# Will this change to a Trainium2 kernel pass its check?

The kernel runs 3 model parts in a row (beit, dsv2, gptneo) on the 8 cores of one Trainium2 chip. It is written with Tile and Bass and kept as a source tree under src/, which a build step joins into one file. The check builds it, runs it in the instruction-level simulator with the race detector on, and compares the outputs with a reference. The source before the change passes.

## The change

~~~diff
--- a/src/beit/attention.py
+++ b/src/beit/attention.py
@@ -6,7 +6,7 @@
 from src.common.softmax import attend
 ACT = mybir.ActivationFunctionType
 SCORES = (0, 1, 2, 6)
-def run(nc, arena, c, t, s, at):
+def run(nc, arena, c, t, s, at, more):
     bv = first_column("beit_b_v")
     own = (slice(0, 64), slice(64, 128))
     for n in (NUMBER["beit.hank0"], NUMBER["beit.hank1"]):
@@ -22,6 +22,8 @@
         q = slice(i * 128, (i + 1) * 128)
         if i == 0:
             nc.tensor.wait_ge(s.act, of_v[1])
+        if i == 3:
+            more()
         for r in range(4):
             for h in range(2):
                 mm = nc.tensor.matmul(arena.banks[4][own[h], q], t.v[:, r, own[h]], t.pt[:, h, r, q], start=r == 0, stop=r == 3)
--- a/src/beit/stages.py
+++ b/src/beit/stages.py
@@ -49,29 +49,30 @@
     with tc.tile_critical(name="beit_in", done=done):
         sp = k.load(done, "beit.wo", "beit.wo")
         sp = stream.own(nc, s, done, dsv2_loads.own_tiles(k.d, k.ins, k.on_sp), k.d.wkvo, sp)
-        k.load(done, "beit.bor", "dsv2.wqr", sp)
+        k.load(done, "beit.bor", "dsv2.wg0", sp)
         warm(nc, arena, c, 5, 12)
         at = norm_in.run(nc, arena, c, t, s)
         done.update({(s.dve, at[2] - 1): [c.cols_a[:]], (s.dve, at[2]): [c.cols_b[:]]})
         at = qkv.run(nc, arena, c, t, s, at)
-        at = mix.run(nc, arena, c, t, s, at)
-        settle(done, s, at, [t.x, t.h, t.hT, t.stats, t.aggr, t.small, t.wq, t.wk, t.wv, t.qT, t.kT, t.v, t.p, t.pt, t.mixT, t.hank,
+        at = mix.run(nc, arena, c, t, s, at, lambda: routing.gates(nc, arena, c, k.d, s))
+        settle(done, s, at, [k.d.grow, t.x, t.h, t.hT, t.stats, t.aggr, t.small, t.wq, t.wk, t.wv, t.qT, t.kT, t.v, t.p, t.pt, t.mixT, t.hank,
                              t.gb, c.eye, c.flip, c.ones, c.first, c.rows_a, c.rows_b, c.eps6, *arena.banks])
 def feed_forward(k):
     nc, tc, arena, c, s, t = k.nc, k.tc, k.arena, k.c, k.s, k.b
     land = [t.mixr, *mlp.landing(t), t.yall0, t.yall1, t.yall2, t.yall3, *dsv2.landing(k), k.d.rall, k.d.wkv]
     with tc.collective(replica_groups=EVERY, shared_outs=[x[:] for x in land], sems=15) as cc:
         scatter(cc, 0, t.mixr[:], t.mixT[:], "R p (S c) -> S p R c")
-        dsv2.route(k)
+        dsv2.count(k)
         own_rows(k)
         vectors(k)
         dsv2.columns(k)
+        dsv2.rank(k)
         dsv2.fold_query(k)
         done = {}
         with tc.tile_critical(name="beit_out", done=done):
             stream.behind(nc, t.mixr[:])
             k.load(done, "beit.wup", "beit.wdn")
-            warm(nc, arena, c, 6, 10)
+            warm(nc, arena, c, 6, 3)
             at = out_proj.project(nc, arena, c, t, s)
             warm(nc, arena, c, 6, 12)
             at = out_proj.norm(nc, arena, c, t, s, at)
@@ -88,7 +89,7 @@
         with tc.tile_critical(name="beit_mlp", done=done):
             nc.scalar.preload_act_table_set("gelu_apprx_tanh_and_others")
             stream.behind(nc, t.hall0[:])
-            k.load(done, "dsv2.sg1", "dsv2.wg2")
+            k.load(done, "dsv2.wg1", "dsv2.wg1")
             warm(nc, arena, c, 6, 1)
             at = mlp.up(nc, arena, c, t, s)
             done[(s.pe, at[0])] = [t.wup[:], *[x[:] for x in mlp.landing(t)]]
--- a/src/common/order.py
+++ b/src/common/order.py
@@ -1,10 +1,10 @@
 ORDER = (
     "beit.x0", "beit.x1", "beit.x2", "beit.x3", "beit.wq", "beit.wk", "beit.wv", "beit.hank0", "beit.hank1",
-    "beit.wo", "beit.bor", "beit.lsr", "dsv2.cos", "dsv2.sin", "dsv2.grow", "dsv2.lift", "dsv2.wqr",
+    "beit.wo", "beit.bor", "beit.lsr", "dsv2.cos", "dsv2.sin", "dsv2.grow", "dsv2.lift", "dsv2.wqr", "dsv2.sg1", "dsv2.wg0",
     "beit.wup", "beit.wdn",
-    "dsv2.sg1", "dsv2.wg2",
+    "dsv2.wg1",
     "gptneo.k0", "gptneo.k1", "dsv2.wo", "dsv2.su1",
-    "dsv2.wu1", "dsv2.wg1", "dsv2.wg0", "dsv2.wu0", "dsv2.wu4", "dsv2.wd0", "dsv2.wd1", "dsv2.wd2", "dsv2.wd3",
+    "dsv2.wu0", "dsv2.wu1", "dsv2.wg2", "dsv2.wu2", "dsv2.wd0", "dsv2.wd1", "dsv2.wd2", "dsv2.wd3",
     "gptneo.wq", "gptneo.wk", "gptneo.wv",
     "gptneo.v0", "gptneo.v1", "gptneo.wo",
 )
--- a/src/dsv2/config.py
+++ b/src/dsv2/config.py
@@ -1,6 +1,6 @@
 SCALE = 0.093819419
 HID_TILES = [128] * 6 + [112]
 TILES = 5, 4, 3, 0, 1, 2
-SPLIT = {"g": (("0", 0, 256), ("2", 256, 384), ("1", 384, 704)), "u": (("0", 0, 128), ("4", 128, 384), ("1", 384, 704))}
+SPLIT = {"g": (0, 3, 9, 16), "u": (0, 6, 11, 16)}
 PARTS = slice(0, 256), slice(256, 384)
 
--- a/src/dsv2/experts.py
+++ b/src/dsv2/experts.py
@@ -6,7 +6,7 @@
 ACT = mybir.ActivationFunctionType
 BANKS = {5: (0, 1), 4: (2, 3), 3: (4, 5), 0: (0, 1), 1: (2, 3), 2: (4, 5)}
 TURNED, SPREAD = 6, 7
-NEEDS = {5: ("wg1", "wu1"), 0: ("wg0", "wu0"), 1: ("wu4",), 2: ("wg2",)}
+NEEDS = {0: ("wg0", "wu0"), 3: ("wg1",), 6: ("wu1",), 9: ("wg2",), 11: ("wu2",)}
 def landed(t):
     return t.x0, t.x1, t.x2, t.x3
 def piece(t, a, m):
@@ -42,14 +42,15 @@
         inv_root(nc, self.s, self.h.at["act"], t.rstc[:], out, self.c.eps6[:], 1.0 / 2048)
         self.h.at["act"] += 2
         self.of["root",] = self.s.act, self.h.at["act"]
-    def rows(self, a, m, bank, on_act, free=()):
-        nc, t, tp = self.nc, self.t, self.arena.bank16(bank)
-        x, root = piece(t, a, m), t.rstc[:, a:a + 1]
+    def turn_rows(self, a, m, bank, *free):
+        nc, tp, x = self.nc, self.arena.bank16(bank), piece(self.t, a, m)
         self.wait(nc.tensor, *free)
         for r in range(8):
             last = nc.tensor.transpose(tp[:, r * 128:r * 128 + 128], x[:, r, :], self.c.eye[:])
         self.mark("pe", last, "turned", a, m)
-        dst, src = t.xr[:, a, :, m, :], tp.rearrange("p (r f) -> p r f", r=8)
+    def rows(self, a, m, bank, on_act):
+        nc, t, root = self.nc, self.t, self.t.rstc[:, a:a + 1]
+        dst, src = t.xr[:, a, :, m, :], self.arena.bank16(bank).rearrange("p (r f) -> p r f", r=8)
         engine = nc.scalar if on_act else nc.vector
         self.wait(engine, ("turned", a, m), ("root",))
         if on_act:
@@ -94,7 +95,6 @@
     def products(self, j, n):
         nc, i = self.nc, TILES.index(j)
         if n == 0:
-            arrived(nc.tensor, self.s, *("dsv2." + name for name in NEEDS.get(j, ())))
             self.wait(nc.tensor, *((("hs", x) for x in TILES[:i] if BANKS[x] == BANKS[j]) if i > 2 else [("xs", 14), ("xs", 15)]))
         for k in range(16):
             mm = self.product(j, n, k)
@@ -133,21 +133,25 @@
         for m in range(2):
             for a in range(2):
                 self.shared(a, m)
+        units = list(zip(range(4, 8), ((0, 0), (1, 0), (0, 1), (1, 1))))
+        for bank, (a, m) in units:
+            self.turn_rows(a, m, bank)
         self.roots()
         nc.scalar.preload_act_table_set("silu_and_others")
-        for bank, (a, m) in enumerate(((0, 0), (1, 0), (0, 1), (1, 1))):
-            self.rows(a, m, 4 + bank, bank == 1)
+        for bank, (a, m) in units:
+            self.rows(a, m, bank, bank == 5)
         for a in range(2):
             self.product_shared(a)
         for m in range(2):
-            self.rows(2, m, 4 + m, m == 1, [("xr", m, 0)])
+            self.turn_rows(2, m, 4 + m, ("xr", m, 0))
+            self.rows(2, m, 4 + m, m == 1)
             self.shared(2, m)
-        arrived(nc.tensor, s, *("dsv2." + name for name in NEEDS[5]))
         for k in range(4):
             self.selected(k)
         self.product_shared(2)
         for k in range(16):
             self.wait(nc.tensor, ("xs", k))
+            arrived(nc.tensor, s, *("dsv2." + name for name in NEEDS.get(k, ())))
             if k == 0:
                 self.wait(nc.tensor, *(("hids", a) for a in range(3)), ("root",))
             for j in TILES[0:2]:
--- a/src/dsv2/loads.py
+++ b/src/dsv2/loads.py
@@ -8,8 +8,8 @@
            "dsv2.wo": (t.wo[:], tiles(ins["dsv2_w_o"][:, :]), t.wo)}
     for w, name, a, b in ((t.wg, "g", "dsv2_w_gate", "dsv2_w_sg"), (t.wu, "u", "dsv2_w_up", "dsv2_w_su")):
         expert = tiles(ins[a][0, :, :])
-        for part, first, last in SPLIT[name]:
-            out[f"dsv2.w{name}{part}"] = (w[:, :, first:last], expert[:, :, first:last], w)
+        for part, (first, last) in enumerate(zip(SPLIT[name], SPLIT[name][1:])):
+            out[f"dsv2.w{name}{part}"] = (w[:, first:last, 0:704], expert[:, first:last, :], w)
         out[f"dsv2.s{name}1"] = (w[:, :, 704:880], tiles(ins[b][:, :]), w)
     down, shared = ins["dsv2_w_down"], ins["dsv2_w_sd"]
     out["dsv2.wd0"] = (t.wd[:, 0:5, :], tiles(down[0, 0:640, :]), t.wd)
--- a/src/dsv2/plan.py
+++ b/src/dsv2/plan.py
@@ -25,7 +25,7 @@
     "dsv2.st": ("const", 6528, [128, 384], BF16),
     "dsv2.sel": ("const", 4736, [128, 3, 128], BF16),
     "dsv2.lane": ("up", 0, [128, 1], F32),
-    "dsv2.most": ("up", 32, [128, 1], F32),
+    "dsv2.most": ("up", 32, [128, 4], F32),
     "dsv2.count": ("up", 64, [128, 1], I32),
     "dsv2.some": ("up", 6144, [128, 384], F32),
     "dsv2.rank": ("up", 7680, [128, 384], F32),
--- a/src/dsv2/routing.py
+++ b/src/dsv2/routing.py
@@ -5,23 +5,27 @@
 LEAST = 32
 def constants(nc, t):
     nc.gpsimd.iota(t.lane[:], [[0, 1]], base=1, channel_multiplier=1, allow_small_or_imprecise_dtypes=True)
-def rank(nc, arena, c, t, s):
-    gates = arena.bank(1, 384)
+def gates(nc, arena, c, t, s):
     landed(nc.tensor, s, "dsv2.grow")
-    nc.tensor.matmul(gates, c.ones[0:1, :], t.grow[:], start=True, stop=True).then_inc(s.pe, 1)
-    nc.vector.wait_ge(s.pe, 1)
-    nc.vector.tensor_scalar(t.some[:], gates, 0.0, None, ALU.not_equal).then_inc(s.dve, 1)
-    nc.vector.wait_ge(s.dve, 1)
+    nc.tensor.matmul(arena.bank(1, 384), c.ones[0:1, :], t.grow[:], start=True, stop=True)
+def count(nc, arena, t, s):
+    for a in range(3):
+        tokens = slice(a * 128, a * 128 + 128)
+        nc.vector.tensor_scalar(t.some[:, tokens], arena.bank(1, 384)[:, tokens], 0.0, None, ALU.not_equal, ALU.add,
+                                accum_out=t.most[:, a:a + 1]).then_inc(s.dve, 1)
+    nc.vector.wait_ge(s.dve, 3)
+    nc.vector.tensor_reduce(t.most[:, 3:4], t.most[:, 0:3], mybir.AxisListType.X, ALU.max).then_inc(s.dve, 1)
+    nc.vector.wait_ge(s.dve, 4)
+    nc.vector.tensor_scalar(t.count[:], t.most[:, 3:4], float(LEAST), None, ALU.max).then_inc(s.dve, 1)
+    return 0, 0, 5, 0
+def rank(nc, arena, t, s):
     for a in range(3):
         tile = t.some[:, a * 128:a * 128 + 128]
         nc.vector.tensor_tensor_scan(t.rank[:, a * 128:a * 128 + 128], tile, tile, 0.0, ALU.add, ALU.max).then_inc(s.dve, 1)
-    nc.vector.wait_ge(s.dve, 4)
-    nc.vector.tensor_reduce(t.most[:], t.rank[:, 127:384:128], mybir.AxisListType.X, ALU.max).then_inc(s.dve, 1)
-    nc.vector.wait_ge(s.dve, 5)
-    nc.vector.tensor_scalar(t.count[:], t.most[:], float(LEAST), None, ALU.max).then_inc(s.dve, 1)
+    nc.vector.tensor_copy(t.gates[:], arena.bank(1, 384)).then_inc(s.dve, 1)
+    nc.vector.wait_ge(s.dve, 3)
     nc.vector.scalar_tensor_tensor(t.st[:], t.rank[:], t.lane[:], t.some[:], ALU.is_equal, ALU.mult).then_inc(s.dve, 1)
-    nc.vector.tensor_copy(t.gates[:], gates).then_inc(s.dve, 1)
-    return 1, 0, 8, 0
+    return 0, 0, 5, 0
 def columns(nc, t, s):
     n = nc.tensor.value_load(t.count[0:1, 0:1], min_val=LEAST, max_val=128)
     one, three = nc.tensor.shape_register(0), nc.tensor.shape_register(1)
--- a/src/dsv2/start.py
+++ b/src/dsv2/start.py
@@ -16,11 +16,16 @@
     with k.tc.tile_critical(name="dsv2_fold_q", done=done):
         at = weights.fold_query(k.nc, k.c, t, s)
         settle(done, s, at, [t.half, t.wqr, t.wqc, k.c.cols_b])
-def route(k):
+def count(k):
     s, t, done = k.s, k.d, {}
-    with k.tc.tile_critical(name="dsv2_route", done=done):
-        at = routing.rank(k.nc, k.arena, k.c, t, s)
-        settle(done, s, at, [t.grow, t.some, t.rank, t.most, t.lane, t.count, t.gates, t.st, k.c.ones, k.arena.banks[1]])
+    with k.tc.tile_critical(name="dsv2_count", done=done):
+        at = routing.count(k.nc, k.arena, t, s)
+        settle(done, s, at, [t.some, t.most, t.count, k.arena.banks[1]])
+def rank(k):
+    s, t, done = k.s, k.d, {}
+    with k.tc.tile_critical(name="dsv2_rank", done=done):
+        at = routing.rank(k.nc, k.arena, t, s)
+        settle(done, s, at, [t.some, t.rank, t.lane, t.gates, t.st, k.arena.banks[1]])
 def columns(k):
     s, done = k.s, {}
     with k.tc.tile_critical(name="dsv2_columns", done=done):
~~~

## Review

The diff moves the gates matmul into the beit_in critical section of src/beit/stages.py and passes k.d and routing to it. What does src/beit/stages.py import, which tiles does each section's done map cover, and which loads stand before and after the moved work?

~~~text
$ cat -n src/beit/stages.py | sed -n '1,80p'
1	from src.beit import attention as mix
2	from src.beit import finish, loads, mlp, norm_in, out_proj, qkv
3	from src.common import consts, stream
4	from src.common.exchange import EVERY, gather, scatter
5	from src.common.sems import settle
6	from src.common.warm import warm
7	from src.dsv2 import loads as dsv2_loads
8	from src.dsv2 import routing
9	from src.dsv2 import start as dsv2
10	def flat(x):
11	    return x[:].rearrange("p r k c -> p r (k c)")
12	def start(k):
13	    nc, c, s, t, d = k.nc, k.c, k.s, k.b, k.d
14	    nc.scalar.preload_act_table_set("natural_log_exp_and_others")
15	    done = {}
16	    with k.tc.tile_critical(name="loads_in", done=done):
17	        consts.load_first(nc, c, s, k.ins)
18	        k.load(done, "beit.x0", "beit.hank1")
19	        consts.load_columns(nc, c, s, k.ins)
20	        k.on_sp = nc.sync.partition_id()
21	        nc.sync.nop().then_inc(s.sp, 1)
22	        nc.scalar.nop().then_inc(s.act, 1)
23	        done.update({(s.sp, 10): [c.rows_a[:], c.rows_b[:]], (s.act, 1): [c.first[:]]})
24	    with k.tc.tile_critical(name="pid_dve", done={(s.dve, 1): []}):
25	        k.on_dve = nc.vector.partition_id()
26	        nc.vector.nop().then_inc(s.dve, 1)
27	    consts.build(nc, c)
28	    routing.constants(nc, d)
29	    done = {}
30	    with k.tc.tile_critical(name="own", done=done):
31	        out_proj.choose(nc, c, t, s, k.on_dve)
32	        dsv2.choose(k)
33	        done.update({(s.dve, 2): [t.sel[:], c.eye[:]], (s.dve, 4): [d.mine[:]]})
34	def vectors(k):
35	    arena, c, s, t, done = k.arena, k.c, k.s, k.b, {}
36	    with k.tc.tile_critical(name="beit_vec", done=done):
37	        at = out_proj.vectors(k.nc, arena, c, t, s)
38	        settle(done, s, at, [t.lsa, t.lsr, t.bls, c.cols_a, c.ones, arena.banks[3]])
39	def own_rows(k):
40	    nc, s, t, done = k.nc, k.s, k.b, {}
41	    with k.tc.tile_critical(name="beit_own", done=done):
42	        out_proj.own_rows(nc, k.arena, t).then_inc(s.pe, 1)
43	        k.pid = nc.gpsimd.partition_id()
44	        nc.gpsimd.nop().then_inc(s.pool, 1)
45	        done.update({(s.pe, 1): [t.sel[:], t.x[:], k.arena.banks[5][:]], (s.pool, 1): []})
46	def attention(k):
47	    nc, tc, arena, c, s, t = k.nc, k.tc, k.arena, k.c, k.s, k.b
48	    done = {}
49	    with tc.tile_critical(name="beit_in", done=done):
50	        sp = k.load(done, "beit.wo", "beit.wo")
51	        sp = stream.own(nc, s, done, dsv2_loads.own_tiles(k.d, k.ins, k.on_sp), k.d.wkvo, sp)
52	        k.load(done, "beit.bor", "dsv2.wqr", sp)
53	        warm(nc, arena, c, 5, 12)
54	        at = norm_in.run(nc, arena, c, t, s)
55	        done.update({(s.dve, at[2] - 1): [c.cols_a[:]], (s.dve, at[2]): [c.cols_b[:]]})
56	        at = qkv.run(nc, arena, c, t, s, at)
57	        at = mix.run(nc, arena, c, t, s, at)
58	        settle(done, s, at, [t.x, t.h, t.hT, t.stats, t.aggr, t.small, t.wq, t.wk, t.wv, t.qT, t.kT, t.v, t.p, t.pt, t.mixT, t.hank,
59	                             t.gb, c.eye, c.flip, c.ones, c.first, c.rows_a, c.rows_b, c.eps6, *arena.banks])
60	def feed_forward(k):
61	    nc, tc, arena, c, s, t = k.nc, k.tc, k.arena, k.c, k.s, k.b
62	    land = [t.mixr, *mlp.landing(t), t.yall0, t.yall1, t.yall2, t.yall3, *dsv2.landing(k), k.d.rall, k.d.wkv]
63	    with tc.collective(replica_groups=EVERY, shared_outs=[x[:] for x in land], sems=15) as cc:
64	        scatter(cc, 0, t.mixr[:], t.mixT[:], "R p (S c) -> S p R c")
65	        dsv2.route(k)
66	        own_rows(k)
67	        vectors(k)
68	        dsv2.columns(k)
69	        dsv2.fold_query(k)
70	        done = {}
71	        with tc.tile_critical(name="beit_out", done=done):
72	            stream.behind(nc, t.mixr[:])
73	            k.load(done, "beit.wup", "beit.wdn")
74	            warm(nc, arena, c, 6, 10)
75	            at = out_proj.project(nc, arena, c, t, s)
76	            warm(nc, arena, c, 6, 12)
77	            at = out_proj.norm(nc, arena, c, t, s, at)
78	            done.update({(s.act, at[1] - 1): [t.hs0[:]], (s.dve, at[2] - 1): [t.hs1[:]], (s.act, at[1]): [t.hs2[:]], (s.dve, at[2]): [t.hs3[:]]})
79	            at = out_proj.turn_residual(nc, arena, c, t, s, at)
80	            settle(done, s, at, [t.mixr, t.wo, t.lsa, t.bor, t.x1, t.stats, t.aggr, t.small, t.hn, t.x1bT, t.bls, c.eye, c.eye32, c.halves, c.ones,
~~~

src/beit/stages.py lines 50 to 59 showed the loads before the moved work and the tiles settled after it. The diff moves load names in the order. Which lines in src/ place, load, wait for or count the renamed weights and the stream?

~~~text
$ grep -rnE 'k\.load\(|def load|ORDER|NEEDS|arrived|landed\(|def (behind|own|settle)|wqr|grow|\bsg1|SPLIT|wkvo' src
src/gptneo/loads.py:3:def loads(t, ins):
src/schedule.py:23:    def load(self, done, first, last, at=0):
src/common/stream.py:1:from src.common.order import NUMBER, ORDER
src/common/stream.py:6:        dst, src, tensor = loads[ORDER[n]]
src/common/stream.py:13:def landed(engine, s, *names):
src/common/stream.py:16:def behind(nc, x):
src/common/stream.py:18:def own(nc, s, done, pairs, tensor, at):
src/common/order.py:1:ORDER = (
src/common/order.py:3:    "beit.wo", "beit.bor", "beit.lsr", "dsv2.cos", "dsv2.sin", "dsv2.grow", "dsv2.lift", "dsv2.wqr",
src/common/order.py:5:    "dsv2.sg1", "dsv2.wg2",
src/common/order.py:11:NUMBER = {name: n for n, name in enumerate(ORDER)}
src/common/consts.py:48:def load_columns(nc, c, s, ins):
src/common/consts.py:54:def load_first(nc, c, s, ins):
src/common/sems.py:9:def settle(done, s, at, tensors):
src/beit/stages.py:18:        k.load(done, "beit.x0", "beit.hank1")
src/beit/stages.py:39:def own_rows(k):
src/beit/stages.py:50:        sp = k.load(done, "beit.wo", "beit.wo")
src/beit/stages.py:51:        sp = stream.own(nc, s, done, dsv2_loads.own_tiles(k.d, k.ins, k.on_sp), k.d.wkvo, sp)
src/beit/stages.py:52:        k.load(done, "beit.bor", "dsv2.wqr", sp)
src/beit/stages.py:73:            k.load(done, "beit.wup", "beit.wdn")
src/beit/stages.py:91:            k.load(done, "dsv2.sg1", "dsv2.wg2")
src/beit/out_proj.py:20:def own_rows(nc, arena, t):
src/beit/loads.py:8:def loads(t, ins):
src/dsv2/stages.py:19:            k.load(done, "gptneo.k0", "dsv2.su1")
src/dsv2/stages.py:49:    with tc.collective(replica_groups=EVERY, shared_outs=[x[:] for x in (*hidden.landed(t), t.ssall)], sems=5) as cc:
src/dsv2/stages.py:57:        for n, (dst, src) in enumerate(zip(hidden.landed(t), out_proj.sent(t))):
src/dsv2/stages.py:73:        k.load(done, "dsv2.wu1", "gptneo.wv")
src/dsv2/stages.py:77:        settle(done, s, h.last(), [*hidden.landed(t), t.xr, t.xs, t.ssall, t.rstc, t.gates, t.st, t.sel, t.sils, t.hids, t.sil, t.hs, t.hT, t.hid, t.hid6,
src/dsv2/stages.py:82:    land = [*landed(t), t.y16all, t.y1all0, t.y1all1, t.y1all2, t.y1all3, g.oall]
src/dsv2/stages.py:98:            k.load(done, "gptneo.v0", "gptneo.wo")
src/dsv2/stages.py:109:    scatter(cc, 1 + n, landed(t)[n][:], src[:] if n > 1 else src[:].rearrange("p (s c) -> p s c", s=8))
src/dsv2/stages.py:110:def landed(t):
src/dsv2/down.py:32:            landed(nc.tensor, self.s, "dsv2.wd0", "dsv2.wd1", "dsv2.wd2", "dsv2.wd3")
src/dsv2/experts.py:3:from src.common.stream import landed as arrived
src/dsv2/experts.py:9:NEEDS = {5: ("wg1", "wu1"), 0: ("wg0", "wu0"), 1: ("wu4",), 2: ("wg2",)}
src/dsv2/experts.py:10:def landed(t):
src/dsv2/experts.py:15:    return landed(t)[2 * part + m][:, :, at:at + 128]
src/dsv2/experts.py:97:            arrived(nc.tensor, self.s, *("dsv2." + name for name in NEEDS.get(j, ())))
src/dsv2/experts.py:132:        arrived(nc.tensor, s, "dsv2.sg1", "dsv2.su1")
src/dsv2/experts.py:145:        arrived(nc.tensor, s, *("dsv2." + name for name in NEEDS[5]))
(63 lines in all)
~~~

src/dsv2/stages.py line 73 loads from dsv2.wu1 to gptneo.wv, the diff has no hunk for that file, and its new order sets dsv2.wu0 before dsv2.wu1. src/common/stream.py uses ORDER at line 6. How does it turn a load range into transfers, what semaphore and count does each transfer raise, and what does landed wait for?

~~~text
$ cat -n src/common/stream.py | sed -n '1,40p'
1	from src.common.order import NUMBER, ORDER
2	from src.common.sems import RING
3	def issue(nc, s, loads, done, first, last, at=0):
4	    numbers = range(NUMBER[first], NUMBER[last] + 1)
5	    for i, n in enumerate(numbers):
6	        dst, src, tensor = loads[ORDER[n]]
7	        if n >= RING:
8	            nc.sync.wait_ge(s.ring[n % RING], 16 * (n // RING))
9	        nc.sync.dma_start(dst, src).then_inc(s.ring[n % RING], 16)
10	        nc.sync.nop().then_inc(s.sp, 1)
11	        done[(s.sp, at + i + 1)] = [tensor[:]]
12	    return at + len(numbers)
13	def landed(engine, s, *names):
14	    for name in names:
15	        engine.wait_ge(s.ring[NUMBER[name] % RING], 16 * (NUMBER[name] // RING + 1))
16	def behind(nc, x):
17	    nc.sync.keepalive_nop([nc.sync.lower_ap(x)])
18	def own(nc, s, done, pairs, tensor, at):
19	    for dst, src in pairs:
20	        nc.sync.dma_start(dst, src).then_inc(s.own, 16)
21	    nc.sync.nop().then_inc(s.sp, 1)
22	    done[(s.sp, at + 1)] = [tensor[:]]
23	    return at + 1
~~~

The diff's order puts dsv2.wu0 just before dsv2.wu1, while the grep printed a load from dsv2.wu1 at line 73 of src/dsv2/stages.py. Which ranges does that file load, in which section, and which tiles does each section settle?

~~~text
$ cat -n src/dsv2/stages.py | sed -n '1,80p'
1	from contextlib import contextmanager
2	from src.beit import stages as beit
3	from src.common import stream
4	from src.common.counts import Counts, finish
5	from src.common.exchange import EVERY, gather, scatter
6	from src.common.sems import settle
7	from src.common.warm import warm
8	from src.dsv2 import attention as mix
9	from src.dsv2.start import landing
10	from src.dsv2.config import PARTS
11	from src.dsv2 import down as out_sums, experts as hidden, finish as total, latents, lift, out_proj, query
12	from src.gptneo import stages as gptneo
13	def attention(k):
14	    nc, tc, arena, c, s, t = k.nc, k.tc, k.arena, k.c, k.s, k.d
15	    with tc.collective(replica_groups=EVERY, shared_outs=[x[:] for x in (t.lat, t.mix0, t.mix1, t.mix2, t.mix3)], sems=5) as cc:
16	        done = {}
17	        with tc.tile_critical(name="dsv2_entry", done=done):
18	            nc.sync.wait_ge(s.pe, 5)
19	            k.load(done, "gptneo.k0", "dsv2.su1")
20	            warm(nc, arena, c, 1, 3)
21	            at = latents.norm(nc, arena, c, t, s)
22	            query.piece(nc, arena, t, 0)
23	            query.piece(nc, arena, t, 1)
24	            at = latents.turn(nc, arena, c, t, s, at)
25	            done[(s.dve, at[2])] = [t.lsrc[:], arena.banks[0][:], arena.banks[7][:]]
26	            query.piece(nc, arena, t, 2)
27	            at = query.roots(nc, arena, c, t, s, at)
28	            done[(s.dve, at[2])] = [arena.banks[3][:]]
29	            at = query.last_piece(nc, arena, t, s, at)
30	            settle(done, s, at, [t.wqc, t.latn, t.ktmp, t.krot, t.kcs, t.small, *landing(k), t.rall, t.rq, t.qn, t.qr, t.qtab,
31	                                 c.eye, c.ones, c.ones32, c.cols_b, c.eps6, *[arena.banks[i] for i in (1, 2, 4, 5)]])
32	        gather(cc, 4, beit.flat(t.lat), t.lsrc[:].rearrange("p k c -> p (k c)"))
33	        beit.rows(k)
34	        done = {}
35	        with tc.tile_critical(name="dsv2_mix", done=done):
36	            warm(nc, arena, c, 1, 4)
37	            at = lift.run(nc, arena, c, t, s)
38	            at, left = mix.run(nc, arena, c, t, s, at)
39	            for n, x in enumerate(mix.sent(t)):
40	                finish(done, (s.act, left[n]), x)
41	            settle(done, s, at, [t.lat, t.latv, t.lift, t.kn, t.v, t.qn, t.qr, t.p, t.pt, t.small,
42	                                 c.eye, c.ones, c.mask, *arena.banks])
43	        for n, (dst, src) in enumerate(zip((t.mix0, t.mix1, t.mix2, t.mix3), mix.sent(t))):
44	            gather(cc, n, dst[:], src[:])
45	        for h in range(2):
46	            gptneo.keys(k, h)
47	def experts(k):
48	    nc, tc, arena, c, s, t = k.nc, k.tc, k.arena, k.c, k.s, k.d
49	    with tc.collective(replica_groups=EVERY, shared_outs=[x[:] for x in (*hidden.landed(t), t.ssall)], sems=5) as cc:
50	        done = {}
51	        with tc.tile_critical(name="dsv2_out", done=done):
52	            warm(nc, arena, c, 5, 3)
53	            at = out_proj.run(nc, arena, c, t, s)
54	            done.update({(s.dve, 6): [t.xgs0[:]], (s.dve, 7): [t.xgs1[:]], (s.dve, 9): [t.xgs2[:]], (s.dve, 10): [t.xgs3[:]], (s.dve, 11): [t.x2T[:]]})
55	            settle(done, s, at, [t.wo, t.mix0, t.mix1, t.mix2, t.mix3, *landing(k), t.mine, t.resid, t.residg, c.cols_b, c.ones, c.eye,
56	                                 *[arena.banks[i] for i in (0, 1, 4, 5)]])
57	        for n, (dst, src) in enumerate(zip(hidden.landed(t), out_proj.sent(t))):
58	            gather(cc, n, dst[:], src[:])
59	        done = {}
60	        with tc.tile_critical(name="dsv2_ss", done=done):
61	            at = out_proj.squares(nc, arena, c, t, s)
62	            done[(s.dve, 2)] = [t.x2T[:]]
63	            settle(done, s, at, [t.sq, t.ssrow, c.ones, c.eye, arena.banks[2], arena.banks[3]])
64	        gather(cc, 4, t.ssall[:], t.ssrow[:], "R p c -> S (R p) c")
65	    done = {}
66	    with tc.tile_critical(name="dsv2_x2rows", done=done):
67	        at = total.residual_rows(nc, arena, c, t, s)
68	        settle(done, s, at, [t.x2T, t.x2n, c.eye32, arena.banks[5], arena.banks[6]])
69	    done, h = {}, Counts(s)
70	    k.tile = out_sums.Rows(nc, arena, t, s, None, 0)
71	    with tc.tile_critical(name="dsv2_up", done=done):
72	        stream.behind(nc, t.x0[:])
73	        k.load(done, "dsv2.wu1", "gptneo.wv")
74	        warm(nc, arena, c, 7, 3)
75	        of_products = hidden.Experts(nc, arena, c, t, s, h, k.slots).run(k.tile.fill)
76	        finish(done, of_products, t.wg, t.wu, t.xs)
77	        settle(done, s, h.last(), [*hidden.landed(t), t.xr, t.xs, t.ssall, t.rstc, t.gates, t.st, t.sel, t.sils, t.hids, t.sil, t.hs, t.hT, t.hid, t.hid6,
78	                                   t.wd, c.ones, c.eye, c.ones32, c.eps6, *arena.banks])
79	@contextmanager
80	def sums(k):
~~~

The loads go by position: src/common/stream.py lines 4 to 11 issue every name of a range, and line 15 waits on the ring slot of the number. Line 73 starts at dsv2.wu1, number 27 in the new order, one after dsv2.wu0. Does load in src/schedule.py, printed at line 23, change the range or raise the ring count for a skipped name?

~~~text
$ cat -n src/schedule.py | sed -n '1,70p'
1	from src.beit import stages as beit
2	from src.common import consts, stream
3	from src.common.arena import Arena, Names
4	from src.common.sems import Sems
5	from src.dsv2 import stages as dsv2
6	from src.dsv2 import loads as dsv2_loads
7	from src.dsv2 import plan as dsv2_plan
8	from src.beit import loads as beit_loads
9	from src.beit import plan as beit_plan
10	from src.gptneo import loads as gptneo_loads
11	from src.gptneo import plan as gptneo_plan
12	from src.gptneo import stages as gptneo
13	class Kernel:
14	    def __init__(self, tc, ins, outs):
15	        self.tc, self.nc, self.ins, self.outs = tc, tc.nc, ins, outs
16	        self.arena = Arena(tc.nc)
17	        self.c = Names(self.arena, consts.TABLE)
18	        self.s = Sems(tc)
19	        self.b = Names(self.arena, beit_plan.TABLE)
20	        self.d = Names(self.arena, dsv2_plan.TABLE)
21	        self.g = Names(self.arena, gptneo_plan.TABLE)
22	        self.loads = beit_loads.loads(self.b, ins) | dsv2_loads.loads(self.d, ins) | gptneo_loads.loads(self.g, ins)
23	    def load(self, done, first, last, at=0):
24	        return stream.issue(self.nc, self.s, self.loads, done, first, last, at)
25	    def out(self, *pairs):
26	        with self.tc.If(self.on_sp == 0):
27	            for dst, src in pairs:
28	                self.nc.sync.dma_start(dst, src)
29	def run(tc, ins, outs):
30	    k = Kernel(tc, ins, outs)
31	    beit.start(k)
32	    beit.attention(k)
33	    beit.feed_forward(k)
34	    dsv2.attention(k)
35	    dsv2.experts(k)
36	    with dsv2.sums(k) as cc:
37	        dsv2.last_tokens(k, cc)
38	        dsv2.rows(k, 0)
39	        dsv2.spread(k, cc, 0)
40	        dsv2.rows(k, 1)
41	        dsv2.spread(k, cc, 1)
42	        gptneo.begin(k)
43	        dsv2.spread(k, cc, 2)
44	        dsv2.sent(k, cc, 0)
45	        dsv2.sent(k, cc, 1)
46	        beit.output(k)
47	        gptneo.attend(k)
48	        dsv2.spread(k, cc, 3)
49	        gptneo.sent(k, cc)
50	        dsv2.sent(k, cc, 2)
51	        dsv2.last_sum(k, cc)
52	        gptneo.output(k)
~~~

src/common/stream.py line 9 raises s.ring by 16 for each transfer and line 8 makes the sync engine wait for the slot's earlier transfer. How large is RING, and which lines of src/ name s.ring, so that another increment could stand in for a transfer that is not issued?

~~~text
$ grep -rnE 'RING|\bring\b|issue\(|stream\.|NUMBER\[|semaphore' src
src/gptneo/attention.py:3:from src.common.sems import RING
src/gptneo/attention.py:29:    for load in (NUMBER["gptneo.v0"], NUMBER["gptneo.v1"]):
src/gptneo/attention.py:30:        nc.tensor.wait_ge(s.ring[load % RING], 16 * (load // RING + 1))
src/gptneo/weights.py:3:from src.common.sems import RING
src/gptneo/weights.py:6:    load = NUMBER[f"gptneo.k{h}"]
src/gptneo/weights.py:7:    nc.tensor.wait_ge(s.ring[load % RING], 16 * (load // RING + 1))
src/gptneo/out_proj.py:5:from src.common.sems import RING
src/gptneo/out_proj.py:11:    load = NUMBER["gptneo.wo"]
src/gptneo/out_proj.py:12:    nc.tensor.wait_ge(s.ring[load % RING], 16 * (load // RING + 1))
src/gptneo/qkv.py:4:from src.common.sems import RING
src/gptneo/qkv.py:9:    w, load = getattr(t, name), NUMBER["gptneo." + name]
src/gptneo/qkv.py:10:    nc.tensor.wait_ge(s.ring[load % RING], 16 * (load // RING + 1))
src/schedule.py:24:        return stream.issue(self.nc, self.s, self.loads, done, first, last, at)
src/common/stream.py:2:from src.common.sems import RING
src/common/stream.py:3:def issue(nc, s, loads, done, first, last, at=0):
src/common/stream.py:4:    numbers = range(NUMBER[first], NUMBER[last] + 1)
src/common/stream.py:7:        if n >= RING:
src/common/stream.py:8:            nc.sync.wait_ge(s.ring[n % RING], 16 * (n // RING))
src/common/stream.py:9:        nc.sync.dma_start(dst, src).then_inc(s.ring[n % RING], 16)
src/common/stream.py:15:        engine.wait_ge(s.ring[NUMBER[name] % RING], 16 * (NUMBER[name] // RING + 1))
src/common/sems.py:1:RING = 24
src/common/sems.py:4:        self.pe, self.act, self.dve, self.pool, self.sp = (tc.alloc_semaphore(n) for n in ("pe", "act", "dve", "pool", "sp"))
src/common/sems.py:5:        self.own = tc.alloc_semaphore("own")
src/common/sems.py:6:        self.first = tc.alloc_semaphore("first")
src/common/sems.py:7:        self.cols_a, self.cols_b = tc.alloc_semaphore("cols_a"), tc.alloc_semaphore("cols_b")
src/common/sems.py:8:        self.ring = [tc.alloc_semaphore(f"ring{i}") for i in range(RING)]
src/common/softmax.py:7:def attend(nc, arena, c, s, at, widths, ring, group, scores, p, m, turned, dst, on_act, after, mix, leave, idle=None, fill=None):
src/common/softmax.py:9:    count, ahead = len(widths), len(ring) // group
src/common/softmax.py:21:            sb, pn, k = arena.bank(ring[(n + 1) % len(ring)], widths[n + 1]), p[:, (n + 1) % 3, 0:widths[n + 1]], 4 * n + 4
src/beit/stages.py:51:        sp = stream.own(nc, s, done, dsv2_loads.own_tiles(k.d, k.ins, k.on_sp), k.d.wkvo, sp)
src/beit/stages.py:72:            stream.behind(nc, t.mixr[:])
src/beit/stages.py:90:            stream.behind(nc, t.hall0[:])
src/beit/norm_in.py:5:from src.common.sems import RING
src/beit/norm_in.py:13:    load, var, rstd = NUMBER[f"beit.x{i}"], t.aggr[:, i, 1:2], t.small[:, i:i + 1]
src/beit/norm_in.py:14:    nc.vector.wait_ge(s.ring[load % RING], 16 * (load // RING + 1))
src/beit/norm_in.py:22:    load, total, minus, squares = NUMBER["beit.x3"], t.small[:, 4:5], t.small[:, 5:6], t.small[:, 6:7]
src/beit/norm_in.py:24:        nc.scalar.wait_ge(s.ring[load % RING], 16 * (load // RING + 1))
src/beit/mlp.py:5:from src.common.sems import RING
src/beit/mlp.py:12:    load = NUMBER["beit.wup"]
src/beit/mlp.py:13:    nc.tensor.wait_ge(s.ring[load % RING], 16 * (load // RING + 1))
(67 lines in all)
~~~

load in src/schedule.py line 24 passes the range through unchanged, and RING is 24, so number 26 uses ring 2 with a wait for 32. Hazards opened: no wu0 transfer, wg bytes written earlier, bank 1 reused inside attention, and routing order. Where does src/dsv2/plan.py, which the diff edits, place wg, wu, grow, some and most?

~~~text
$ cat -n src/dsv2/plan.py | sed -n '1,80p'
1	from src.common.arena import BF16, F32, I32
2	TABLE = {
3	    "dsv2.wqr": ("raw", 0, [128, 16, 384], BF16),
4	    "dsv2.wkv": ("raw", 12288, [128, 8, 576], BF16),
5	    "dsv2.wkvo": ("raw", 21504, [128, 2, 576], BF16),
6	    "dsv2.wkvs": ("raw", 23808, [128, 576], BF16),
7	    "dsv2.wqc": ("attn", 0, [128, 8, 512], BF16),
8	    "dsv2.lift": ("attn", 17408, [128, 4, 512], BF16),
9	    "dsv2.wo": ("attn", 21504, [128, 16, 256], BF16),
10	    "dsv2.wg": ("gate", 0, [128, 16, 880], BF16),
11	    "dsv2.wu": ("up", 0, [128, 16, 880], BF16),
12	    "dsv2.wd": ("down", 0, [128, 7, 2048], BF16),
13	    "dsv2.half": ("act", 2048, [128, 3, 384], F32),
14	    "dsv2.halfo": ("act", 2048, [128, 576], F32),
15	    "dsv2.gown": ("const", 9984, [128, 2], F32),
16	    "dsv2.mine": ("const", 10016, [128, 4], F32),
17	    "dsv2.qtab": ("const", 3200, [128, 384], F32),
18	    "dsv2.cs": ("const", 4736, [128, 3, 128], BF16),
19	    "dsv2.kcs": ("const", 5504, [64, 128], BF16),
20	    "dsv2.cst": ("const", 7296, [128, 2, 96], BF16),
21	    "dsv2.tab": ("const", 7680, [128, 384], BF16),
22	    "dsv2.town": ("const", 8448, [128, 64], BF16),
23	    "dsv2.grow": ("const", 8960, [1, 384], BF16),
24	    "dsv2.gates": ("const", 5760, [128, 384], BF16),
25	    "dsv2.st": ("const", 6528, [128, 384], BF16),
26	    "dsv2.sel": ("const", 4736, [128, 3, 128], BF16),
27	    "dsv2.lane": ("up", 0, [128, 1], F32),
28	    "dsv2.most": ("up", 32, [128, 1], F32),
29	    "dsv2.count": ("up", 64, [128, 1], I32),
30	    "dsv2.some": ("up", 6144, [128, 384], F32),
31	    "dsv2.rank": ("up", 7680, [128, 384], F32),
32	    "dsv2.lsrc": ("const", 7296, [128, 5, 64], BF16),
33	    "dsv2.latn": ("const", 7936, [64, 512], BF16),
34	    "dsv2.krot": ("const", 8960, [64, 2, 64], BF16),
35	    "dsv2.ktmp": ("const", 9216, [64, 2, 64], F32),
36	    "dsv2.small": ("const", 9728, [128, 64], F32),
37	    "dsv2.hT0": ("attn", 8192, [128, 8, 2, 64], BF16),
38	    "dsv2.hT1": ("attn", 10240, [128, 8, 2, 64], BF16),
39	    "dsv2.hT2": ("attn", 12288, [128, 8, 2, 64], BF16),
40	    "dsv2.hT3": ("attn", 14336, [128, 8, 2, 64], BF16),
41	    "dsv2.rall": ("act", 0, [1, 8, 64], F32),
42	    "dsv2.rq": ("act", 2048, [128, 384], F32),
43	    "dsv2.lat": ("early", 8192, [128, 8, 5, 64], BF16),
44	    "dsv2.mix0": ("early", 13312, [128, 8, 256], BF16),
45	    "dsv2.mix1": ("early", 17408, [128, 8, 128], BF16),
46	    "dsv2.mix2": ("early", 19456, [128, 8, 256], BF16),
47	    "dsv2.mix3": ("early", 23552, [128, 8, 128], BF16),
48	    "dsv2.resid": ("early", 25600, [128, 6, 2, 64], BF16),
49	    "dsv2.qn": ("early", 27648, [128, 2, 384], BF16),
50	    "dsv2.qr": ("early", 29184, [128, 2, 384], BF16),
51	    "dsv2.kn": ("early", 30720, [128, 2, 384], BF16),
52	    "dsv2.v": ("early", 32256, [128, 3, 256], BF16),
53	    "dsv2.pt": ("early", 33792, [128, 2, 3, 384], BF16),
54	    "dsv2.p": ("early", 38400, [128, 3, 384], BF16),
55	    "dsv2.latv": ("act", 2048, [128, 4, 384], BF16),
56	    "dsv2.mixs0": ("act", 5120, [128, 256], BF16),
57	    "dsv2.mixs1": ("act", 5632, [128, 128], BF16),
58	    "dsv2.mixs2": ("act", 5888, [128, 256], BF16),
59	    "dsv2.mixs3": ("act", 6400, [128, 128], BF16),
60	    "dsv2.x2T": ("raw", 24576, [128, 2, 384], F32),
61	    "dsv2.residg": ("act", 6656, [128, 2, 384], BF16),
62	    "dsv2.xgs0": ("early", 35328, [128, 256], BF16),
63	    "dsv2.xgs1": ("early", 35840, [128, 256], BF16),
64	    "dsv2.xgs2": ("early", 36352, [128, 128], BF16),
65	    "dsv2.xgs3": ("early", 36608, [128, 128], BF16),
66	    "dsv2.sq": ("early", 36864, [128, 2, 384], BF16),
67	    "dsv2.ssrow": ("early", 38400, [1, 384], F32),
68	    "dsv2.x2n": ("act", 5376, [128, 3, 256], F32),
69	    "dsv2.x0": ("raw", 8192, [128, 8, 256], BF16),
70	    "dsv2.x1": ("raw", 12288, [128, 8, 256], BF16),
71	    "dsv2.x2": ("act", 0, [128, 8, 128], BF16),
72	    "dsv2.x3": ("act", 2048, [128, 8, 128], BF16),
73	    "dsv2.xr": ("early", 0, [128, 3, 8, 2, 128], BF16),
74	    "dsv2.xs": ("early", 13312, [128, 16, 3, 128], BF16),
75	    "dsv2.ssall": ("early", 40960, [8, 384], F32),
76	    "dsv2.rstc": ("early", 27648, [128, 3], F32),
77	    "dsv2.sils": ("early", 27712, [128, 3, 176], BF16),
78	    "dsv2.hids": ("early", 28768, [128, 3, 176], BF16),
79	    "dsv2.sil": ("early", 29824, [128, 2, 384], BF16),
80	    "dsv2.hs": ("early", 31360, [128, 2, 384], BF16),
~~~

The diff calls more at i == 3 in src/beit/attention.py, and its gates matmul writes bank 1, which SCORES there also names. Which waits stand before that call on the tensor engine, and do they cover the last reader of bank 1?

~~~text
$ cat -n src/beit/attention.py | sed -n '1,45p'
1	from concourse import mybir
2	from src.beit.qkv import values
3	from src.common.consts import first_column
4	from src.common.order import NUMBER
5	from src.common.sems import RING
6	from src.common.softmax import attend
7	ACT = mybir.ActivationFunctionType
8	SCORES = (0, 1, 2, 6)
9	def run(nc, arena, c, t, s, at):
10	    bv = first_column("beit_b_v")
11	    own = (slice(0, 64), slice(64, 128))
12	    for n in (NUMBER["beit.hank0"], NUMBER["beit.hank1"]):
13	        nc.tensor.wait_ge(s.ring[n % RING], 16 * (n // RING + 1))
14	    def scores(tiles):
15	        for n in tiles:
16	            lo = 384 - 128 * (n // 2)
17	            nc.tensor.matmul(arena.bank(SCORES[n % 4]), c.flip[:], t.hank[:, n % 2, lo:lo + 512], start=True, stop=False)
18	        for n in tiles:
19	            q = slice(n // 2 * 128, n // 2 * 128 + 128)
20	            nc.tensor.matmul(arena.bank(SCORES[n % 4]), t.qT[own[n % 2], q], t.kT[own[n % 2], :], start=False, stop=True).then_inc(s.pe, 1)
21	    def mix(i):
22	        q = slice(i * 128, (i + 1) * 128)
23	        if i == 0:
24	            nc.tensor.wait_ge(s.act, of_v[1])
25	        for r in range(4):
26	            for h in range(2):
27	                mm = nc.tensor.matmul(arena.banks[4][own[h], q], t.v[:, r, own[h]], t.pt[:, h, r, q], start=r == 0, stop=r == 3)
28	        mm.then_inc(s.pe, 1)
29	    def leave(i):
30	        q = slice(i * 128, (i + 1) * 128)
31	        nc.scalar.activation(t.mixT[:, q], arena.bank(4)[:, q], ACT.Identity, bias=c.cols_a[:, bv:bv + 1], scale=1.0).then_inc(s.act, 1)
32	    of_v = []
33	    nc.tensor.wait_ge(s.dve, at[2])
34	    nc.tensor.wait_ge(s.act, at[1])
35	    at, left = attend(nc, arena, c, s, at, [512] * 8, SCORES, 2, scores, t.p, t.small[:, 8:40], (3, 7),
36	                      lambda n: t.pt[:, n % 2, :, n // 2 * 128:n // 2 * 128 + 128], (0, 2, 4, 6),
37	                      {0: (5, (0, 1)), 1: (6, (2, 3)), 2: (7, (4, 5)), 3: (8, (6, 7))}, mix, leave,
38	                      (5, 6), lambda n, pe, act: values(nc, arena, t, s, n, pe, act, of_v))
39	    return at
~~~

Number 26 needs a count of 32 on ring 2, and number 2, beit.x2, gives 16 of it by src/common/stream.py line 9. The previous ring list was cut short of its 67 lines in all. Which lines of src/ name a ring semaphore, and does one other than line 9 raise or clear it?

~~~text
$ grep -rnE 's\.ring\b|self\.ring\b|sem_clear|clear\(|\.ring\[.*inc' src
src/gptneo/attention.py:30:        nc.tensor.wait_ge(s.ring[load % RING], 16 * (load // RING + 1))
src/gptneo/weights.py:7:    nc.tensor.wait_ge(s.ring[load % RING], 16 * (load // RING + 1))
src/gptneo/out_proj.py:12:    nc.tensor.wait_ge(s.ring[load % RING], 16 * (load // RING + 1))
src/gptneo/qkv.py:10:    nc.tensor.wait_ge(s.ring[load % RING], 16 * (load // RING + 1))
src/common/stream.py:8:            nc.sync.wait_ge(s.ring[n % RING], 16 * (n // RING))
src/common/stream.py:9:        nc.sync.dma_start(dst, src).then_inc(s.ring[n % RING], 16)
src/common/stream.py:15:        engine.wait_ge(s.ring[NUMBER[name] % RING], 16 * (NUMBER[name] // RING + 1))
src/common/sems.py:8:        self.ring = [tc.alloc_semaphore(f"ring{i}") for i in range(RING)]
src/beit/norm_in.py:14:    nc.vector.wait_ge(s.ring[load % RING], 16 * (load // RING + 1))
src/beit/norm_in.py:24:        nc.scalar.wait_ge(s.ring[load % RING], 16 * (load // RING + 1))
src/beit/mlp.py:13:    nc.tensor.wait_ge(s.ring[load % RING], 16 * (load // RING + 1))
src/beit/mlp.py:33:    nc.tensor.wait_ge(s.ring[load % RING], 16 * (load // RING + 1))
src/beit/attention.py:13:        nc.tensor.wait_ge(s.ring[n % RING], 16 * (n // RING + 1))
src/beit/out_proj.py:27:        nc.tensor.wait_ge(s.ring[load % RING], 16 * (load // RING + 1))
src/beit/out_proj.py:35:    nc.tensor.wait_ge(s.ring[load % RING], 16 * (load // RING + 1))
src/beit/qkv.py:14:        nc.tensor.wait_ge(s.ring[n % RING], 16 * (n // RING + 1))
src/beit/qkv.py:33:        nc.tensor.wait_ge(s.ring[load % RING], 16 * (load // RING + 1))
src/dsv2/lift.py:8:    nc.tensor.wait_ge(s.ring[load % RING], 16 * (load // RING + 1))
src/dsv2/weights.py:14:        engine.wait_ge(s.ring[load % RING], 16 * (load // RING + 1))
src/dsv2/weights.py:44:        nc.vector.wait_ge(s.ring[load % RING], 16 * (load // RING + 1))
src/dsv2/out_proj.py:26:    nc.tensor.wait_ge(s.ring[load % RING], 16 * (load // RING + 1))
~~~

That list is complete: src/common/stream.py line 9 alone in src/ raises a ring, and no line clears one. src/dsv2/plan.py put wg at offset 0 of gate, wu, some and most in up. Which other tiles of src/ lie in gate or up, and could an earlier wg0 or sg1 transfer meet them?

~~~text
$ grep -rnE '"gate"|"up"' src
src/gptneo/plan.py:9:    "gptneo.oall": ("gate", 16384, [128, 8, 256], BF16),
src/gptneo/plan.py:10:    "gptneo.xT": ("up", 20480, [128, 16, 16], BF16),
src/gptneo/plan.py:11:    "gptneo.cen": ("up", 20992, [128, 16, 16], F32),
src/gptneo/plan.py:12:    "gptneo.sq": ("up", 22016, [128, 16, 16], BF16),
src/gptneo/plan.py:13:    "gptneo.hg": ("up", 23040, [128, 16, 17], BF16),
src/gptneo/plan.py:14:    "gptneo.rst": ("up", 23584, [128, 16], F32),
src/gptneo/plan.py:15:    "gptneo.qf": ("up", 23808, [128, 32], F32),
src/gptneo/plan.py:16:    "gptneo.qb": ("up", 23936, [128, 32], BF16),
src/gptneo/plan.py:17:    "gptneo.vn": ("up", 24000, [128, 32], F32),
src/gptneo/plan.py:18:    "gptneo.prod": ("up", 24128, [128, 32], F32),
src/gptneo/plan.py:19:    "gptneo.sT": ("up", 24256, [128, 32], F32),
src/gptneo/plan.py:20:    "gptneo.pT": ("up", 24384, [128, 32], BF16),
src/gptneo/plan.py:21:    "gptneo.mix": ("up", 24448, [128, 32], BF16),
src/gptneo/plan.py:22:    "gptneo.small": ("up", 24512, [32, 16], F32),
src/gptneo/plan.py:23:    "gptneo.diag": ("up", 24576, [32, 32], F32),
src/gptneo/plan.py:24:    "gptneo.p": ("up", 24704, [32, 128], BF16),
src/gptneo/plan.py:25:    "gptneo.os": ("up", 24960, [128, 16, 16], BF16),
src/gptneo/plan.py:26:    "gptneo.xb": ("up", 25472, [128, 16, 16], F32),
src/gptneo/plan.py:27:    "gptneo.o": ("up", 26496, [128, 2, 128], BF16),
src/gptneo/plan.py:28:    "gptneo.pe": ("up", 27008, [32, 129], F32),
src/gptneo/plan.py:29:    "gptneo.kn": ("up", 27552, [128, 32], F32),
src/common/arena.py:7:    "gate": (10752, 28160),
src/common/arena.py:8:    "up": (38912, 28160),
src/beit/plan.py:21:    "beit.lsa": ("up", 1024, [128, 512], BF16),
src/beit/plan.py:22:    "beit.bor": ("up", 2048, [1, 1024], BF16),
src/beit/plan.py:23:    "beit.lsr": ("up", 4096, [1, 1024], BF16),
src/beit/plan.py:29:    "beit.hall0": ("up", 10240, [128, 8, 2, 64], BF16),
src/beit/plan.py:30:    "beit.hall1": ("up", 12288, [128, 8, 2, 64], BF16),
src/beit/plan.py:31:    "beit.hall2": ("up", 14336, [128, 8, 2, 64], BF16),
src/beit/plan.py:32:    "beit.hall3": ("up", 16384, [128, 8, 2, 64], BF16),
src/beit/plan.py:33:    "beit.yall0": ("up", 18432, [128, 8, 2, 64], BF16),
src/beit/plan.py:34:    "beit.yall1": ("up", 20480, [128, 8, 2, 64], BF16),
src/beit/plan.py:35:    "beit.yall2": ("up", 22528, [128, 8, 2, 64], BF16),
src/beit/plan.py:36:    "beit.yall3": ("up", 24576, [128, 8, 2, 64], BF16),
src/beit/plan.py:37:    "beit.mixr": ("up", 26624, [128, 8, 64], BF16),
src/dsv2/plan.py:10:    "dsv2.wg": ("gate", 0, [128, 16, 880], BF16),
src/dsv2/plan.py:11:    "dsv2.wu": ("up", 0, [128, 16, 880], BF16),
src/dsv2/plan.py:27:    "dsv2.lane": ("up", 0, [128, 1], F32),
src/dsv2/plan.py:28:    "dsv2.most": ("up", 32, [128, 1], F32),
src/dsv2/plan.py:29:    "dsv2.count": ("up", 64, [128, 1], I32),
(57 lines in all)
~~~

src/beit/attention.py lines 35 to 38 hand mix to attend, so waits before the i == 3 call lie in src/common/softmax.py, which the ring list printed at line 7. Which waits on the tensor engine precede mix for the last group, and do they follow the exp that reads bank 1?

~~~text
$ cat -n src/common/softmax.py | sed -n '1,60p'
1	from concourse import mybir
2	from src.common.pe import turn
3	from src.common.warm import warm
4	ALU = mybir.AluOpType
5	ACT = mybir.ActivationFunctionType
6	AX = mybir.AxisListType
7	def attend(nc, arena, c, s, at, widths, ring, group, scores, p, m, turned, dst, on_act, after, mix, leave, idle=None, fill=None):
8	    pe, act, dve, pool = at
9	    count, ahead = len(widths), len(ring) // group
10	    of_scores, of_exp, evac, left, due = {}, {}, {}, {}, []
11	    def form(g):
12	        tiles = range(g * group, min((g + 1) * group, count))
13	        scores(tiles)
14	        for i, n in enumerate(tiles):
15	            of_scores[n] = pe + i + 1
16	        return len(tiles)
17	    for g in range(ahead):
18	        pe += form(g)
19	    for n in range(-1, count + 1):
20	        if n + 1 < count:
21	            sb, pn, k = arena.bank(ring[(n + 1) % len(ring)], widths[n + 1]), p[:, (n + 1) % 3, 0:widths[n + 1]], 4 * n + 4
22	            nc.vector.wait_ge(s.pe, of_scores[n + 1])
23	            nc.vector.tensor_reduce(m[:, k:k + 1], sb, AX.X, ALU.max, negate=True).then_inc(s.dve, 1)
24	            dve += 1
25	            nc.scalar.wait_ge(s.dve, dve)
26	            nc.scalar.activation(pn, sb, ACT.Exp, bias=m[:, k:k + 1], scale=1.0, accum_out=m[:, k + 1:k + 2]).then_inc(s.act, 1)
27	            act += 1
28	            of_exp[n + 1] = act
29	        if 0 <= n < count:
30	            pn, k, w = p[:, n % 3, 0:widths[n]], 4 * n, widths[n]
31	            nc.vector.wait_ge(s.act, of_exp[n])
32	            nc.vector.reciprocal(m[:, k + 2:k + 3], m[:, k + 1:k + 2]).then_inc(s.dve, 1)
33	            nc.vector.wait_ge(s.dve, dve + 1)
34	            nc.vector.tensor_scalar(pn, pn, m[:, k + 2:k + 3], None, ALU.mult).then_inc(s.dve, 1)
35	            dve += 2
36	            nc.tensor.wait_ge(s.dve, dve)
37	            if n >= 2:
38	                nc.tensor.wait_ge(*evac[n - 2])
39	            tp = arena.bank16(turned[n % 2])
40	            turn(nc, tp, (pn[:, r * 128:(r + 1) * 128] for r in range(w // 128)), c.eye).then_inc(s.pe, 1)
41	            pe += 1
42	            of_turn = pe
43	            if (n + 1) % group == 0 and n + 1 + (ahead - 1) * group < count:
44	                pe += form((n + 1) // group + ahead - 1)
45	            if fill is not None:
46	                pe, act = fill(n, pe, act)
47	            if idle is not None and n >= idle[1]:
48	                warm(nc, arena, c, idle[0], 1)
49	        for h, ready in due:
50	            nc.scalar.wait_ge(s.pe, ready)
51	            leave(h)
52	            act += 1
53	            left[h] = act
54	        due = []
55	        if n >= 1:
56	            w = widths[n - 1]
57	            src = arena.bank16(turned[(n - 1) % 2])[:, 0:w].rearrange("p (r t) -> p r t", t=128)
58	            if n - 1 in on_act:
59	                nc.scalar.wait_ge(s.pe, before_turn)
60	                nc.scalar.copy(dst(n - 1), src).then_inc(s.act, 1)
~~~

The wu0 hazard is decided by what the tensor engine meets in src/dsv2/experts.py, changed by the diff near line 133. Which waits stand ahead of the k loop there, and is the engine bound to reach the NEEDS wait at k = 0?

~~~text
$ cat -n src/dsv2/experts.py | sed -n '86,165p'
86	            self.mark("act", nc.scalar.copy(dst, src), "xs", k)
87	        else:
88	            self.wait(nc.vector, ("selected", k))
89	            self.mark("dve", nc.vector.tensor_copy(dst, src), "xs", k)
90	    def product(self, j, n, k):
91	        t, out = self.t, self.arena.bank(BANKS[j][n], 384).rearrange("p (a n) -> p a n", a=3)
92	        return self.nc.tensor.matmul(out.shape_from_register(self.three), (t.wg, t.wu)[n][:, k, j * 128:j * 128 + 128],
93	                                     t.xs[:, k, :, :].shape_from_register(self.three), start=k == 0, stop=k == 15)
94	    def products(self, j, n):
95	        nc, i = self.nc, TILES.index(j)
96	        if n == 0:
97	            arrived(nc.tensor, self.s, *("dsv2." + name for name in NEEDS.get(j, ())))
98	            self.wait(nc.tensor, *((("hs", x) for x in TILES[:i] if BANKS[x] == BANKS[j]) if i > 2 else [("xs", 14), ("xs", 15)]))
99	        for k in range(16):
100	            mm = self.product(j, n, k)
101	        self.mark("pe", mm, "product", j, n)
102	    def hidden(self, j):
103	        nc, t, i = self.nc, self.t, TILES.index(j)
104	        n, (gate, up) = 64 if j == 5 else 128, (self.arena.bank(bank, 384) for bank in BANKS[j])
105	        sil, hs = t.sil[0:n, i % 2, :], t.hs[0:n, i % 2, :]
106	        before = TILES[i - 2] if i > 1 else None
107	        self.wait(nc.scalar, ("product", j, 0), ("hs", before))
108	        self.mark("act", nc.scalar.activation(sil, gate[0:n, :], ACT.Silu), "sil", j)
109	        self.wait(nc.vector, ("product", j, 1), ("sil", j), ("turned", before))
110	        self.mark("dve", nc.vector.tensor_tensor(hs, up[0:n, :], sil, ALU.mult), "hs", j)
111	    def turn(self, j):
112	        nc, t, i, tp = self.nc, self.t, TILES.index(j), self.arena.bank16(TURNED)
113	        n = 64 if j == 5 else 128
114	        before, last = TILES[i - 2] if i > 1 else None, TILES[i - 1] if i else None
115	        self.wait(nc.tensor, ("hs", j), ("hT", last), ("xs", 14))
116	        for a in range(3):
117	            mm = nc.tensor.transpose(tp[:, a * 128:a * 128 + n], t.hs[0:n, i % 2, a * 128:a * 128 + 128], self.c.eye[0:n, 0:n])
118	        self.mark("pe", mm, "turned", j)
119	        self.wait(nc.scalar, ("turned", j), ("spread", before))
120	        self.mark("act", nc.scalar.copy(t.hT[:, i % 2, :, 0:n], tp[:, 0:384].rearrange("p (a f) -> p a f", a=3)[:, :, 0:n]), "hT", j)
121	    def spread(self, j):
122	        nc, t, i, out = self.nc, self.t, TILES.index(j), self.arena.bank(SPREAD, 384)
123	        n = 64 if j == 5 else 128
124	        self.wait(nc.tensor, ("hT", j), ("hid", TILES[i - 1]) if i else ("spread",))
125	        for a in range(3):
126	            mm = nc.tensor.matmul(out[0:n, a * 128:a * 128 + 128], t.hT[:, i % 2, a, 0:n], t.st[:, a * 128:a * 128 + 128], start=True, stop=True)
127	        self.mark("pe", mm, "spread", j)
128	        self.wait(nc.vector, ("spread", j))
129	        self.mark("dve", nc.vector.tensor_tensor(t.hid[0:n, j, :], out[0:n, :], t.gates[0:n, :], ALU.mult), "hid", j)
130	    def run(self, fill):
131	        nc, s = self.nc, self.s
132	        arrived(nc.tensor, s, "dsv2.sg1", "dsv2.su1")
133	        for m in range(2):
134	            for a in range(2):
135	                self.shared(a, m)
136	        self.roots()
137	        nc.scalar.preload_act_table_set("silu_and_others")
138	        for bank, (a, m) in enumerate(((0, 0), (1, 0), (0, 1), (1, 1))):
139	            self.rows(a, m, 4 + bank, bank == 1)
140	        for a in range(2):
141	            self.product_shared(a)
142	        for m in range(2):
143	            self.rows(2, m, 4 + m, m == 1, [("xr", m, 0)])
144	            self.shared(2, m)
145	        arrived(nc.tensor, s, *("dsv2." + name for name in NEEDS[5]))
146	        for k in range(4):
147	            self.selected(k)
148	        self.product_shared(2)
149	        for k in range(16):
150	            self.wait(nc.tensor, ("xs", k))
151	            if k == 0:
152	                self.wait(nc.tensor, *(("hids", a) for a in range(3)), ("root",))
153	            for j in TILES[0:2]:
154	                for n in range(2):
155	                    mm = self.product(j, n, k)
156	            if k < 12:
157	                self.selected(k + 4)
158	        last = self.h.mark("pe", mm)
159	        for j in TILES[0:2]:
160	            self.of["product", j, 0] = self.of["product", j, 1] = last
161	        self.turn_shared()
162	        a, b, c, d, e, f = TILES
163	        self.hidden(a)
164	        self.hidden(b)
165	        self.products(c, 0)
~~~

src/dsv2/experts.py lines 149 to 157 start the k loop in which the diff waits for wg0 and wu0 at k = 0, ahead of the products. The attend lines place the last group's turn behind exp 7; lines past 60 were not read. The printed gate and up lists were cut, and show wg and gptneo.oall in gate. Does the missing transfer of wu0 stop the changed kernel?

## Verdict

1. The diff moves wg0 and sg1 into beit_in, splits wg and wu by k, reorders ORDER, moves the gates matmul into attention and divides routing in two.
2. Before: src/dsv2/stages.py line 73 loads dsv2.wu1 to gptneo.wv. In the old order wu1 directly follows su1, so line 19 and line 73 leave no gap.
3. Now: the new order puts wu0 (number 26) between su1 (25) and wu1 (27). The diff leaves lines 19 and 73 alone. issue (src/common/stream.py line 4) covers 22 to 25, then 27 to 36; number 26 is never issued.
4. Main risk: at k = 0 the tensor engine waits for wu0. By line 15 with RING = 24 this is ring 2 at 16 * (1 + 1) = 32. Line 9 alone raises rings in src/. ORDER has 40 names, so ring 2 serves numbers 2 and 26; beit.x2 gives 16. The wait is never met, so the engine stops before the products.
5. Bank 1: src/common/softmax.py lines 31 to 36 put the tensor engine behind exp 7, after bank 1's last exp, tile 5. That mix(3) follows at step 8 is likely; lines past 60 and the banks of values are unread, so this stays open, weighed low.
6. Bytes: the printed gate entries are wg and gptneo.oall, none from beit, though the list was cut. most ends at 32 + 16 = 48, below count at 64.
7. Routing's accumulated count was not checked in the library: open, weighed low. Outcome: deadlock.

Forecast: deadlock.

## The check

~~~text
tile_stack_beit_dsv2_gptneo.py: 48 modules, 2087 lines
E   concourse.bass_interp.DeadlockException: Deadlock detected!
Core 5 deadlocked waiting for Sem101 (pe), sem=122 is_ge 153 in I-4762
Core 5 deadlocked waiting for Sem101 (pe), sem=122 is_ge 156 in I-4787
Core 5 deadlocked waiting for Sem112 (ring2), sem=16 is_ge 32 in I-2165
Core 5 deadlocked waiting for Sem101 (pe), sem=122 is_ge 124 in I-2187
Core 5 deadlocked waiting for Sem101 (pe), sem=122 is_ge 123 in I-2176
(cores stuck: [0, 1, 2, 3, 4, 5, 6, 7]; every core's waits and its program are in check.log)
1 failed
~~~

## Finding the cause

The run answered yes: each core stuck, with ring2 at 16 and a wait for 32. The message does not name the engine of that wait. Which engine do the instructions I-2165, I-2176 and I-2187 belong to in check.log?

~~~text
$ grep -rnE 'I-2165|I-2176|I-2187|Core 0 deadlocked' check.log
19: Core 5 deadlocked waiting for Sem112 (ring2), sem=16 is_ge 32 in instruction I-2165
20: Core 5 deadlocked waiting for Sem101 (pe), sem=122 is_ge 124 in instruction I-2187
21: Core 5 deadlocked waiting for Sem101 (pe), sem=122 is_ge 123 in instruction I-2176
1154: Core 6 deadlocked waiting for Sem112 (ring2), sem=16 is_ge 32 in instruction I-2165
1155: Core 6 deadlocked waiting for Sem101 (pe), sem=122 is_ge 124 in instruction I-2187
1156: Core 6 deadlocked waiting for Sem101 (pe), sem=122 is_ge 123 in instruction I-2176
1255: Core 7 deadlocked waiting for Sem112 (ring2), sem=16 is_ge 32 in instruction I-2165
1256: Core 7 deadlocked waiting for Sem101 (pe), sem=122 is_ge 124 in instruction I-2187
1257: Core 7 deadlocked waiting for Sem101 (pe), sem=122 is_ge 123 in instruction I-2176
1521: Core 2 deadlocked waiting for Sem112 (ring2), sem=16 is_ge 32 in instruction I-2165
1522: Core 2 deadlocked waiting for Sem101 (pe), sem=122 is_ge 124 in instruction I-2187
1523: Core 2 deadlocked waiting for Sem101 (pe), sem=122 is_ge 123 in instruction I-2176
1660: Core 3 deadlocked waiting for Sem112 (ring2), sem=16 is_ge 32 in instruction I-2165
1661: Core 3 deadlocked waiting for Sem101 (pe), sem=122 is_ge 124 in instruction I-2187
1662: Core 3 deadlocked waiting for Sem101 (pe), sem=122 is_ge 123 in instruction I-2176
1734: Core 1 deadlocked waiting for Sem112 (ring2), sem=16 is_ge 32 in instruction I-2165
1735: Core 1 deadlocked waiting for Sem101 (pe), sem=122 is_ge 124 in instruction I-2187
1736: Core 1 deadlocked waiting for Sem101 (pe), sem=122 is_ge 123 in instruction I-2176
2074: I-2491:  PE Matmult [WORKER 1] Core 0 deadlocked
2075: Core 0 deadlocked waiting for Sem101 (pe), sem=122 is_ge 153 in instruction I-4762
2076: Core 0 deadlocked waiting for Sem101 (pe), sem=122 is_ge 156 in instruction I-4787
2077: Core 0 deadlocked waiting for Sem112 (ring2), sem=16 is_ge 32 in instruction I-2165
2078: Core 0 deadlocked waiting for Sem101 (pe), sem=122 is_ge 124 in instruction I-2187
(51 lines in all)
~~~

A longer load range in src/dsv2/stages.py adds one sync increment, by src/common/stream.py lines 10 and 11. Which lines of src/ name dsv2.wu0 or wu1, or the sync count s.sp, so that another reader of that count would be met?

~~~text
$ grep -rnE 'wu0|wu1|s\.sp\b' src
src/common/stream.py:10:        nc.sync.nop().then_inc(s.sp, 1)
src/common/stream.py:11:        done[(s.sp, at + i + 1)] = [tensor[:]]
src/common/stream.py:21:    nc.sync.nop().then_inc(s.sp, 1)
src/common/stream.py:22:    done[(s.sp, at + 1)] = [tensor[:]]
src/common/order.py:7:    "dsv2.wu0", "dsv2.wu1", "dsv2.wg2", "dsv2.wu2", "dsv2.wd0", "dsv2.wd1", "dsv2.wd2", "dsv2.wd3",
src/beit/stages.py:21:        nc.sync.nop().then_inc(s.sp, 1)
src/beit/stages.py:23:        done.update({(s.sp, 10): [c.rows_a[:], c.rows_b[:]], (s.act, 1): [c.first[:]]})
src/dsv2/stages.py:73:        k.load(done, "dsv2.wu1", "gptneo.wv")
src/dsv2/experts.py:9:NEEDS = {0: ("wg0", "wu0"), 3: ("wg1",), 6: ("wu1",), 9: ("wg2",), 11: ("wu2",)}
~~~

check.log names the engine: I-2165 is a PE wait for ring2 at 32, I-2176 a DVE copy and I-2187 an ACT copy of later xs pieces, both behind PE. The src/ grep shows line 73 of src/dsv2/stages.py as the load that still begins at dsv2.wu1, with s.sp named in src/common/stream.py and src/beit/stages.py. Does starting that range at dsv2.wu0 let the run finish?

The message names ring2 at 16 against a wait for 32, held by PE in I-2165 on each printed core. The wait is the one for dsv2.wu0 at k = 0, from NEEDS in src/dsv2/experts.py line 9. The changed ORDER gives wu0 number 26, so src/common/stream.py line 15 asks ring 26 % 24 = 2 for 16 * (26 // 24 + 1) = 32. Number 2, beit.x2, supplies 16. The other 16 never comes: src/dsv2/stages.py line 19 ends at su1 (25) and line 73 starts at wu1 (27). Moving wu0 ahead of wu1 in src/common/order.py line 7 without moving the start of line 73 set it off. DVE and ACT then wait for PE counts 123 and 124 while pe stays at 122.

~~~diff
--- a/src/dsv2/stages.py
+++ b/src/dsv2/stages.py
@@ -70,7 +70,7 @@
     k.tile = out_sums.Rows(nc, arena, t, s, None, 0)
     with tc.tile_critical(name="dsv2_up", done=done):
         stream.behind(nc, t.x0[:])
-        k.load(done, "dsv2.wu1", "gptneo.wv")
+        k.load(done, "dsv2.wu0", "gptneo.wv")
         warm(nc, arena, c, 7, 3)
         of_products = hidden.Experts(nc, arena, c, t, s, h, k.slots).run(k.tile.fill)
         finish(done, of_products, t.wg, t.wu, t.xs)
~~~

The sync engine issues number 26 after line 72, ring 2 reaches 32, and the tensor engine passes the wait at k = 0. The other waits in NEEDS concern numbers that are loaded already. The check likely passes with the reordered loads, early gates and split routing kept.

~~~text
tile_stack_beit_dsv2_gptneo.py: 48 modules, 2087 lines
Relative error of output 0 in the simulator: 3.510e-03
Relative error of output 1 in the simulator: 5.961e-03
Relative error of output 2 in the simulator: 6.558e-03
1 passed
~~~

## Why

The change moved dsv2.wu0 ahead of dsv2.wu1 in src/common/order.py, but line 73 of src/dsv2/stages.py still began its load at dsv2.wu1, and line 19 ended at dsv2.su1. As issue in src/common/stream.py loads a range of positions, dsv2.wu0, number 26, was never issued. The tensor engine's wait for it at k = 0 in src/dsv2/experts.py needed ring2 at 32; the deadlocked run showed ring2 at 16. Starting line 73 at dsv2.wu0 was the single edit, and the check then passed, which isolates this cause.

In these runs, the ranges of lines 19 and 73 met without a gap in ORDER in the source before the change and in the version that passed, while the version that deadlocked left out one name that the tensor engine waited for.

Read before the verdict: src/beit/stages.py:1-80, src/common/stream.py:1-40, src/dsv2/stages.py:1-80, src/schedule.py:1-70, src/dsv2/plan.py:1-80, src/beit/attention.py:1-45, src/common/softmax.py:1-60, src/dsv2/experts.py:86-165.
